# Will this change to a Trainium2 kernel pass its check?

The kernel runs 3 model parts in a row (f5, fnetb, gmlpl) on the 8 cores of one Trainium2 chip. It is written with Tile and Bass and kept as a source tree under src/, which a build step joins into one file. The check builds it, runs it in the instruction-level simulator with the race detector on, and compares the outputs with a reference. The source before the change passes.

## The change

~~~diff
--- a/src/f5/attention.py
+++ b/src/f5/attention.py
@@ -67,11 +67,12 @@
             last = nc.tensor.transpose(out[:, i * 128 : (i + 1) * 128], b.mix[:, 3 * half + i, :], self.consts.eye)
         s.wait(nc.vector, s.up("pe", last))
         self.line = s.up("dve", nc.vector.tensor_copy(b.mixT[:, half * HALF : (half + 1) * HALF], out))
-def attend(nc, arena, b, consts, s):
+def attend(nc, arena, b, consts, s, late):
     at = Attention(nc, arena, b, consts, s)
     ahead = iter([(n, i) for n in range(UNITS) for i in range(3)] + [None] * AHEAD)
     for _ in range(AHEAD):
         at.maximum(*next(ahead))
+    late(nc, arena, s, b)
     for n in range(UNITS):
         at.row(n)
         for i in range(3):
@@ -87,5 +88,5 @@
         at.mix(UNITS - 1, i)
     at.turn(1)
     s.keep(b.q0[:, :], b.q1[:, :], b.k0[:, :], b.k1[:, :], b.v[:, :, :, :], b.pT[:, :, :, :], b.mix[:, :, :], b.mixT[:, :], b.negmax16[:, :], b.rsum[:, :, :],
-           consts.all[:, :], *arena.banks(*range(8)), by="pe act dve")
+           consts.all[:, :], *arena.banks(*range(8)), by="pe act dve pool")
 
--- a/src/f5/project.py
+++ b/src/f5/project.py
@@ -39,39 +39,33 @@
         for k in range(KD):
             last = nc.tensor.matmul(out[:, i * 128 : (i + 1) * 128], b.hT[:, k, a * 128 : (a + 1) * 128], b.wv[:, k, :], start=k == 0, stop=k == KD - 1)
     return s.up("pe", last)
-def keep_values(nc, arena, s, b, marks):
-    for g in range(2):
-        dst = b.v[:, 3 * g : 3 * g + 3, :, 0:E]
-        src = arena.bank(6 + g, 384).rearrange("p (i h e) -> p i h e", i=3, h=2)
-        bv = b.bv[:, :].rearrange("p (h e) -> p h e", h=2).unsqueeze(1).broadcast_to([128, 3, 2, E])
-        s.wait(nc.vector, marks[g])
-        last = s.up("dve", nc.vector.tensor_tensor(dst, src, bv, ALU.add))
-    return last
-def raw(nc, arena, s, b, cols, done):
-    return [s.up("act", activate(nc, arena, s, b, cols, part, h, done)) for part in range(2) for h in range(2)]
-def activate(nc, arena, s, b, cols, part, h, done):
+def keep_values(nc, arena, s, b, g, mark=None):
+    dst = b.v[:, 3 * g : 3 * g + 3, :, 0:E]
+    src = arena.bank(6 + g, 384).rearrange("p (i h e) -> p i h e", i=3, h=2)
+    bv = b.bv[:, :].rearrange("p (h e) -> p h e", h=2).unsqueeze(1).broadcast_to([128, 3, 2, E])
+    s.wait(nc.vector, mark)
+    return s.up("dve", nc.vector.tensor_tensor(dst, src, bv, ALU.add))
+def raw(nc, arena, s, b, cols, part, h, done):
     dst, bias = ((b.qraw, "b_q"), (b.kraw, "b_k"))[part]
     s.wait(nc.scalar, done[2 * part + h])
-    return nc.scalar.activation(dst[:, h * HALF : (h + 1) * HALF], arena.bank(2 * part + h, HALF), ACTF.Identity, bias=cols.col(bias), scale=1.0)
-def swap(nc, arena, s, b, consts, made, part, free):
-    src, done = (b.qraw, b.kraw)[part], []
-    for h in range(2):
-        s.wait(nc.tensor, made[2 * part + h], free[h])
-        out = arena.bank((4, 0)[part] + h, HALF)
-        done.append(s.up("pe", nc.tensor.matmul(out, consts.swap, src[:, h * HALF : (h + 1) * HALF], start=True, stop=True)))
-    return done
-def rotate(nc, arena, s, b, swapped, part):
+    ins = nc.scalar.activation(dst[:, h * HALF : (h + 1) * HALF], arena.bank(2 * part + h, HALF), ACTF.Identity, bias=cols.col(bias), scale=1.0)
+    return s.up("act", ins)
+def swap(nc, arena, s, b, consts, part, h, made, free=None):
+    src = (b.qraw, b.kraw)[part]
+    s.wait(nc.tensor, made, free)
+    return s.up("pe", nc.tensor.matmul(arena.bank((4, 2)[part] + h, HALF), consts.swap, src[:, h * HALF : (h + 1) * HALF], start=True, stop=True))
+def sine(nc, arena, s, b, part, h, mark):
+    tmp, at = (b.rot, b.rot2)[part], slice(h * HALF, (h + 1) * HALF)
+    s.wait(nc.vector, mark)
+    return s.up("dve", nc.vector.tensor_tensor(tmp[:, at], arena.bank((4, 2)[part] + h, HALF), b.sinT[:, at], ALU.mult))
+def rotated(nc, s, b, part, at, mark):
     src, tmp = ((b.qraw, b.rot), (b.kraw, b.rot2))[part]
-    for h in range(2):
-        at = slice(h * HALF, (h + 1) * HALF)
-        s.wait(nc.vector, swapped[h])
-        sine = s.up("dve", nc.vector.tensor_tensor(tmp[:, at], arena.bank((4, 0)[part] + h, HALF), b.sinT[:, at], ALU.mult))
-    turned = s.up("dve", nc.vector.tensor_tensor(src[:, :], src[:, :], b.cosT[:, :], ALU.mult))
+    turned = s.up("dve", nc.vector.tensor_tensor(src[:, at], src[:, at], b.cosT[:, at], ALU.mult))
     dsts = ((b.q0, b.q1), (b.k0, b.k1))[part]
     for engine in (nc.vector, nc.gpsimd):
-        s.wait(engine, sine, turned)
-    s.up("dve", nc.vector.tensor_tensor(dsts[0][0:E, :], tmp[0:E, :], src[0:E, :], ALU.add))
-    s.up("pool", nc.gpsimd.tensor_tensor(dsts[1][E:, :], tmp[E:, :], src[E:, :], ALU.add))
+        s.wait(engine, mark, turned)
+    s.up("pool", nc.gpsimd.tensor_tensor(dsts[1][E:, at], tmp[E:, at], src[E:, at], ALU.add))
+    return s.up("dve", nc.vector.tensor_tensor(dsts[0][0:E, at], tmp[0:E, at], src[0:E, at], ALU.add))
 def prepare(nc, s, b):
     fills = ((b.v[:, :, :, E : E + 1], 1.0), (b.q0[E:, :], 0.0), (b.k0[E:, :], 0.0), (b.k0[E : E + 1, :], 1.0),
              (b.q1[0:E, :], 0.0), (b.k1[0:E, :], 0.0), (b.k1[0:1, :], 1.0))
@@ -81,18 +75,24 @@
     prepare(nc, s, b)
     marks = hidden(nc, arena, s, b, stream)
     done = queries_and_keys(nc, arena, s, b, marks)
-    made = raw(nc, arena, s, b, cols, done)
-    first = values(nc, arena, s, b, marks, 0)
-    q = swap(nc, arena, s, b, consts, made, 0, marks[4:6])
-    second = values(nc, arena, s, b, marks, 1)
-    k = swap(nc, arena, s, b, consts, made, 1, made[0:2])
-    s.wait(nc.tensor, made[3])
-    s.up("pe", warm(nc, arena, consts, 2, WARM_ROPE))
-    rotate(nc, arena, s, b, q, 0)
-    rotate(nc, arena, s, b, k, 1)
-    s.wait(nc.tensor, keep_values(nc, arena, s, b, (first, second)))
-    modulate.turn_gates(nc, s, b, consts, arena.bank(6, 128, rows=48))
-    s.keep(b.hT[:, :, :], b.wq[:, :, :], b.wk[:, :, :], b.wv[:, :, :], b.qraw[:, :], b.kraw[:, :], b.rot[:, :], b.rot2[:, :], b.q0[:, :], b.q1[:, :], b.k0[:, :], b.k1[:, :],
-           b.v[:, :, :, :], by="pe act dve pool")
+    k_raw = [raw(nc, arena, s, b, cols, 1, h, done) for h in range(2)]
+    q_raw = [raw(nc, arena, s, b, cols, 0, h, done) for h in range(2)]
+    gates = modulate.turn_gates(nc, s, b, consts, arena.bank(5, 128, rows=48))
+    values(nc, arena, s, b, marks, 0)
+    k = [swap(nc, arena, s, b, consts, 1, h, k_raw[h]) for h in range(2)]
+    q = [swap(nc, arena, s, b, consts, 0, h, q_raw[h], (None, gates)[h]) for h in range(2)]
+    v = values(nc, arena, s, b, marks, 1)
+    warm(nc, arena, consts, 0, WARM_ROPE)
+    sine(nc, arena, s, b, 1, 0, k[0])
+    rotated(nc, s, b, 1, slice(0, T), sine(nc, arena, s, b, 1, 1, k[1]))
+    rotated(nc, s, b, 0, slice(0, HALF), sine(nc, arena, s, b, 0, 0, q[0]))
+    sine(nc, arena, s, b, 0, 1, q[1])
+    keep_values(nc, arena, s, b, 1, v)
+    s.keep(b.hT[:, :, :], b.wq[:, :, :], b.wk[:, :, :], b.wv[:, :, :], b.qraw[:, :], b.kraw[:, :], b.rot[:, :], b.rot2[:, :], b.q0[:, :], b.q1[:, :],
+           b.k0[:, :], b.k1[:, :], b.v[:, :, :, :], by="pe act dve pool")
     s.keep(b.mod[:, :, :], b.cosT[:, :], b.sinT[:, :], b.bv[:, :], cols.cols[:, :], consts.all[:, :], consts.raw[:, :], *arena.banks(*range(8)), by="pe act dve")
+def late(nc, arena, s, b):
+    rotated(nc, s, b, 0, slice(HALF, T), None)
+    keep_values(nc, arena, s, b, 0)
+    s.keep(b.qraw[:, :], b.rot[:, :], b.cosT[:, :], b.bv[:, :], by="dve pool")
 
--- a/src/schedule.py
+++ b/src/schedule.py
@@ -35,9 +35,8 @@
     stream.load([w_mod[0], x[2], w_mod[1]])
     stream.load([(dst[:, :, :], chunks(ins["f5_w_" + n])) for n, dst in (("q", b.wq), ("k", b.wk), ("v", b.wv))])
     stream.load([(b.bv[:, :], ins["f5_b_v"].partition_broadcast(128)), *consts.late(nc)])
-def own_loads(stream, b, f, ins, me):
-    stream.together([(b.x_own[BLOCK * i : BLOCK * (i + 1), :], ins["f5_x"][bass.ds(me * BLOCK + 256 * (2 - i), BLOCK), :]) for i in range(3)])
-    stream.together(loads.token_tables(f, ins, me, 2 * (me // 2) + (me + 1) % 2))
+def own_rows(b, ins, me):
+    return [(b.x_own[BLOCK * i : BLOCK * (i + 1), :], ins["f5_x"][bass.ds(me * BLOCK + 256 * (2 - i), BLOCK), :]) for i in range(3)]
 def blocks_of(out, rows, n):
     return [(out[256 * (n - 1 - k) : 256 * (n - k), :].rearrange("(c i) d -> c i d", i=BLOCK), rows[:, BLOCK * k : BLOCK * (k + 1), :]) for k in range(n)]
 def gmlp_loads(stream, g, own, ins, me):
@@ -88,11 +87,12 @@
             stream.together([(b.rows[0:1, n * D : (n + 1) * D], ins[w].unsqueeze(0)) for n, w in enumerate(("f5_b_o", "f5_b_down"))])
             modulate.gates(nc, b, scratch)
             me = nc.sync.partition_id()
-            own_loads(stream, b, f, ins, me)
+            stream.together(own_rows(b, ins, me))
+            with sections.open("attention", "pe act dve pool") as s:
+                attention.attend(nc, arena, b, consts, s, project.late)
+            stream.together(loads.token_tables(f, ins, me, 2 * (me // 2) + (me + 1) % 2))
             stream.hold()
             stream.load(b.w_down.loads(ins["f5_w_down"]) + weights[0][0:1])
-            with sections.open("attention", "pe act dve") as s:
-                attention.attend(nc, arena, b, consts, s)
             with sections.open("tables", "pe act pool") as s:
                 tables.turn(nc, arena, s, f, consts, 6)
             keep_warm(nc, arena, sections, consts, 4, WARM_MIX)
~~~

## Review

The diff rewrites part of project.py: banks for the swaps move from 4, 5, 0, 1 to 4, 5, 2, 3, and half of the query rotation and one value group move into attention. From the hunk at project.py line 39, which banks, tiles and marks do hidden, queries_and_keys and values use?

~~~text
$ cat -n src/f5/project.py | sed -n '1,80p'
1	from concourse import mybir
2	from src.f5 import modulate
3	from src.common.warm import warm
4	from src.f5.config import E, KD, KT, T, WARM_ROPE
5	from src.f5.rope import by_position, by_row
6	ALU, ACTF = mybir.AluOpType, mybir.ActivationFunctionType
7	HALF = T // 2
8	BY_ACT = (1, 4, 6)
9	def hidden(nc, arena, s, b, stream):
10	    ready = modulate.one_plus(nc, s, b)
11	    s.wait(nc.vector, ready)
12	    stream.step(nc.vector)
13	    s.wait(nc.scalar, ready)
14	    mod, marks = modulate.flat(b), []
15	    for k in range(KD):
16	        dst, src = by_position(b.hT[:, k, :]), by_row(arena.bank16(k, T))
17	        shift, scale = mod[:, k : k + 1], mod[:, 8 + k : 9 + k]
18	        if k in BY_ACT:
19	            marks.append(s.up("act", nc.scalar.activation(dst, src, ACTF.Identity, bias=shift, scale=scale)))
20	        else:
21	            marks.append(s.up("dve", nc.vector.tensor_scalar(dst, src, scale, shift, ALU.mult, ALU.add)))
22	    return marks
23	def queries_and_keys(nc, arena, s, b, marks):
24	    s.wait(nc.tensor, *marks[0:4])
25	    done = []
26	    for k in range(KD):
27	        s.wait(nc.tensor, marks[k])
28	        for part in range(2):
29	            for h in range(2):
30	                ins = nc.tensor.matmul(arena.bank(2 * part + h, HALF), (b.wq, b.wk)[part][:, k, :], b.hT[:, k, h * HALF : (h + 1) * HALF], start=k == 0, stop=k == KD - 1)
31	                if k == KD - 1:
32	                    done.append(s.up("pe", ins))
33	    return done
34	def values(nc, arena, s, b, marks, g):
35	    out = arena.bank(6 + g, 384)
36	    s.wait(nc.tensor, marks[6 + g])
37	    for i in range(3):
38	        a = 3 * g + i
39	        for k in range(KD):
40	            last = nc.tensor.matmul(out[:, i * 128 : (i + 1) * 128], b.hT[:, k, a * 128 : (a + 1) * 128], b.wv[:, k, :], start=k == 0, stop=k == KD - 1)
41	    return s.up("pe", last)
42	def keep_values(nc, arena, s, b, marks):
43	    for g in range(2):
44	        dst = b.v[:, 3 * g : 3 * g + 3, :, 0:E]
45	        src = arena.bank(6 + g, 384).rearrange("p (i h e) -> p i h e", i=3, h=2)
46	        bv = b.bv[:, :].rearrange("p (h e) -> p h e", h=2).unsqueeze(1).broadcast_to([128, 3, 2, E])
47	        s.wait(nc.vector, marks[g])
48	        last = s.up("dve", nc.vector.tensor_tensor(dst, src, bv, ALU.add))
49	    return last
50	def raw(nc, arena, s, b, cols, done):
51	    return [s.up("act", activate(nc, arena, s, b, cols, part, h, done)) for part in range(2) for h in range(2)]
52	def activate(nc, arena, s, b, cols, part, h, done):
53	    dst, bias = ((b.qraw, "b_q"), (b.kraw, "b_k"))[part]
54	    s.wait(nc.scalar, done[2 * part + h])
55	    return nc.scalar.activation(dst[:, h * HALF : (h + 1) * HALF], arena.bank(2 * part + h, HALF), ACTF.Identity, bias=cols.col(bias), scale=1.0)
56	def swap(nc, arena, s, b, consts, made, part, free):
57	    src, done = (b.qraw, b.kraw)[part], []
58	    for h in range(2):
59	        s.wait(nc.tensor, made[2 * part + h], free[h])
60	        out = arena.bank((4, 0)[part] + h, HALF)
61	        done.append(s.up("pe", nc.tensor.matmul(out, consts.swap, src[:, h * HALF : (h + 1) * HALF], start=True, stop=True)))
62	    return done
63	def rotate(nc, arena, s, b, swapped, part):
64	    src, tmp = ((b.qraw, b.rot), (b.kraw, b.rot2))[part]
65	    for h in range(2):
66	        at = slice(h * HALF, (h + 1) * HALF)
67	        s.wait(nc.vector, swapped[h])
68	        sine = s.up("dve", nc.vector.tensor_tensor(tmp[:, at], arena.bank((4, 0)[part] + h, HALF), b.sinT[:, at], ALU.mult))
69	    turned = s.up("dve", nc.vector.tensor_tensor(src[:, :], src[:, :], b.cosT[:, :], ALU.mult))
70	    dsts = ((b.q0, b.q1), (b.k0, b.k1))[part]
71	    for engine in (nc.vector, nc.gpsimd):
72	        s.wait(engine, sine, turned)
73	    s.up("dve", nc.vector.tensor_tensor(dsts[0][0:E, :], tmp[0:E, :], src[0:E, :], ALU.add))
74	    s.up("pool", nc.gpsimd.tensor_tensor(dsts[1][E:, :], tmp[E:, :], src[E:, :], ALU.add))
75	def prepare(nc, s, b):
76	    fills = ((b.v[:, :, :, E : E + 1], 1.0), (b.q0[E:, :], 0.0), (b.k0[E:, :], 0.0), (b.k0[E : E + 1, :], 1.0),
77	             (b.q1[0:E, :], 0.0), (b.k1[0:E, :], 0.0), (b.k1[0:1, :], 1.0))
78	    for dst, value in fills:
79	        s.wait(nc.gpsimd, s.up("pool", nc.gpsimd.memset(dst, value)))
80	def run(nc, arena, s, b, cols, consts, stream):
~~~

project.py showed queries_and_keys waiting on each mark of hidden on the tensor engine, so banks 0 to 7 carry bank16 data until there, and values using banks 6 and 7. The attention hunk puts late after AHEAD calls of maximum. Which query columns, banks and waits do maximum, row and mix use in attention.py, and what is AHEAD?

~~~text
$ cat -n src/f5/attention.py | sed -n '1,80p'
1	from concourse import mybir
2	from src.f5.config import E, KT, SCALE, T
3	ALU, ACTF, AX = mybir.AluOpType, mybir.ActivationFunctionType, mybir.AxisListType
4	HALF = T // 2
5	UNITS = 4
6	AHEAD = 4
7	class Attention:
8	    def __init__(self, nc, arena, b, consts, s):
9	        self.nc, self.arena, self.b, self.consts, self.s = nc, arena, b, consts, s
10	        self.top, self.spent, self.made, self.eaten = [], [], [], []
11	        self.line = self.mixed = None
12	    def operands(self, n):
13	        b, h = self.b, n % 2
14	        return ((b.q0, b.k0), (b.q1, b.k1))[h] + ((E, 0)[h],)
15	    def maximum(self, n, i):
16	        nc, s, b, (q, k, _) = self.nc, self.s, self.b, self.operands(n)
17	        m, a = len(self.top), 3 * (n // 2) + i
18	        out = self.arena.bank(2 * (m % 2), T)
19	        if m >= 2:
20	            s.wait(nc.tensor, self.top[m - 2])
21	        for at, size in ((0, 512), (512, 256)):
22	            last = nc.tensor.matmul(out[:, at : at + size], q[:, a * 128 : (a + 1) * 128], k[:, at : at + size], start=True, stop=True)
23	        s.wait(nc.vector, s.up("pe", last))
24	        self.top.append(s.up("dve", nc.vector.tensor_reduce(b.negmax16[:, m : m + 1], out, AX.X, ALU.max, negate=True)))
25	    def row(self, n):
26	        nc, s, b, (q, _, row) = self.nc, self.s, self.b, self.operands(n)
27	        line = self.arena.bank(7, HALF)[row : row + 1, :]
28	        s.wait(nc.tensor, self.line)
29	        s.wait(nc.tensor, self.top[3 * n + 2])
30	        for i in range(3):
31	            last = nc.tensor.matmul(line[:, i * 128 : (i + 1) * 128], b.negmax16[:, 3 * n + i : 3 * n + i + 1], self.consts.eye, start=True, stop=True)
32	        s.wait(nc.scalar, s.up("pe", last))
33	        half = n // 2
34	        self.line = s.up("act", nc.scalar.copy(q[row : row + 1, half * HALF : (half + 1) * HALF], line))
35	    def weight(self, n, a):
36	        nc, s, b, (q, k, _) = self.nc, self.s, self.b, self.operands(n)
37	        w, half = len(self.spent), n // 2
38	        out = self.arena.bank(4 + w % 2, HALF)
39	        if a == 0:
40	            s.wait(nc.tensor, self.line)
41	        if w >= 2:
42	            s.wait(nc.tensor, self.spent[w - 2])
43	        s.wait(nc.scalar, s.up("pe", nc.tensor.matmul(out, k[:, a * 128 : (a + 1) * 128], q[:, half * HALF : (half + 1) * HALF], start=True, stop=True)))
44	        if a == 0 and n >= 2:
45	            s.wait(nc.scalar, self.eaten[n - 2])
46	        self.spent.append(s.up("act", nc.scalar.activation(b.pT[:, n % 2, a, :], out, ACTF.Exp, scale=SCALE)))
47	    def mix(self, n, i):
48	        nc, s, b, h, half = self.nc, self.s, self.b, n % 2, n // 2
49	        out = self.arena.bank(6, 3 * (E + 1))
50	        if i == 0:
51	            s.wait(nc.tensor, self.spent[6 * n + 5], self.mixed)
52	        for a in range(KT):
53	            last = nc.tensor.matmul(out[:, i * (E + 1) : (i + 1) * (E + 1)], b.pT[:, n % 2, a, i * 128 : (i + 1) * 128], b.v[:, a, h, :], start=a == 0, stop=a == KT - 1)
54	        if i < 2:
55	            return
56	        self.eaten.append(s.up("pe", last))
57	        o = out.rearrange("p (i e) -> p i e", i=3)
58	        s.wait(nc.vector, self.eaten[n])
59	        s.wait(nc.vector, s.up("dve", nc.vector.reciprocal(b.rsum[:, :, :], o[:, :, E : E + 1])))
60	        dst = b.mix[:, 3 * half : 3 * half + 3, h * E : (h + 1) * E]
61	        self.mixed = s.up("dve", nc.vector.tensor_tensor(dst, o[:, :, 0:E], b.rsum[:, :, :].broadcast_to([128, 3, E]), ALU.mult))
62	    def turn(self, half):
63	        nc, s, b = self.nc, self.s, self.b
64	        out = self.arena.bank16(7, HALF)
65	        s.wait(nc.tensor, self.mixed, self.line)
66	        for i in range(3):
67	            last = nc.tensor.transpose(out[:, i * 128 : (i + 1) * 128], b.mix[:, 3 * half + i, :], self.consts.eye)
68	        s.wait(nc.vector, s.up("pe", last))
69	        self.line = s.up("dve", nc.vector.tensor_copy(b.mixT[:, half * HALF : (half + 1) * HALF], out))
70	def attend(nc, arena, b, consts, s):
71	    at = Attention(nc, arena, b, consts, s)
72	    ahead = iter([(n, i) for n in range(UNITS) for i in range(3)] + [None] * AHEAD)
73	    for _ in range(AHEAD):
74	        at.maximum(*next(ahead))
75	    for n in range(UNITS):
76	        at.row(n)
77	        for i in range(3):
78	            at.weight(n, 2 * i)
79	            at.weight(n, 2 * i + 1)
80	            if n:
~~~

attention.py showed AHEAD is 4, so maxima 0 to 3 read query blocks 0 to 2, in the first half; maximum(3, 0) reads q1 columns from 384, whose upper rows late writes on gpsimd with a dropped mark. That is a first open hazard. From sections.open, s.up, s.wait and s.keep in the diff: where are they defined?

~~~text
$ grep -rnE 'def (open|up|wait|keep|hold|together|step|turn_gates|late|token_tables|warm|keep_warm|bank|bank16|banks)\b|(T|E|D|KT|KD|WARM_ROPE|BLOCK) = |sections\.open|import sections|Sections\(' src
src/gmlpl/config.py:2:MINE = FF // 8
src/gmlpl/config.py:3:KD, KF, KT = D // 128, MINE // 128, T // 128
src/schedule.py:22:ORDERED = (mybir.EngineType.PE, mybir.EngineType.Activation, mybir.EngineType.DVE, mybir.EngineType.Pool, mybir.EngineType.SP)
src/schedule.py:70:    sections, stream = Sections(tc), Stream(tc)
src/schedule.py:78:            with sections.open("front", "pe act dve pool") as s:
src/schedule.py:85:            with sections.open("project", "pe act dve pool") as s:
src/schedule.py:94:            with sections.open("attention", "pe act dve") as s:
src/schedule.py:96:            with sections.open("tables", "pe act pool") as s:
src/schedule.py:101:            with sections.open("tail", "pe act dve pool") as s:
src/schedule.py:104:            with sections.open("vectors0", "pe act") as s:
src/schedule.py:119:                with sections.open(f"fnet{i}", "pe act dve pool") as s:
src/schedule.py:126:                    with sections.open("between", "dve pool") as s:
src/schedule.py:129:                with sections.open("residual", "pool") as s:
src/schedule.py:131:                with sections.open("vectors1", "pe act") as s:
src/schedule.py:138:            with sections.open("own", "dve pool") as s:
src/schedule.py:142:        with sections.open("wpos", "pe dve pool") as s:
src/schedule.py:145:            with sections.open("project", "pe act dve") as s:
src/schedule.py:149:            with sections.open("gate", "pe act dve pool") as s:
src/schedule.py:155:            with sections.open("total", "pe act dve") as s:
src/common/warm.py:1:def warm(nc, arena, consts, bank, n, cols=400, at=0):
src/common/warm.py:6:def keep_warm(nc, arena, sections, consts, bank, n, **where):
src/common/warm.py:9:    with sections.open("warm", "pe") as s:
src/common/section.py:6:    def up(self, line, ins, *final):
src/common/section.py:14:    def wait(self, engine, *marks):
src/common/section.py:18:    def keep(self, *tensors, by):
src/common/section.py:32:    def open(self, name, lines):
src/common/arena.py:26:    def bank(self, b, cols=BANK, rows=128, at=0):
src/common/arena.py:29:    def bank16(self, b, cols=2 * BANK, rows=128, at=0):
src/common/arena.py:32:    def banks(self, *numbers):
src/common/stream.py:14:    def together(self, loads, queue=None):
src/common/stream.py:21:    def step(self, engine):
src/common/stream.py:24:    def hold(self, ahead=1):
src/common/consts.py:36:    def late(self, nc):
src/common/exchange.py:5:NODE = 128
src/fnetb/config.py:5:HALF_D = D // 2
src/fnetb/config.py:6:WARM_NORM, WARM_END = 14, (66, 66)
src/fnetb/ffn.py:4:def up(nc, arena, s, f, cols, i, marks):
src/fnetb/loads.py:3:def token_tables(f, ins, pid, sibling):
src/build.py:14:NAME = (SRC / "NAME").read_text().strip()
src/build.py:155:LOADED = {}
(50 lines in all)
~~~

The grep placed Section in src/common/section.py, with open at line 32, and the attention section at schedule.py line 94. Reading section.py: what do up, wait and keep emit, and does a dropped mark have any effect inside the section?

~~~text
$ cat -n src/common/section.py | sed -n '1,60p'
1	from contextlib import contextmanager
2	LINES = ("pe", "act", "dve", "pool", "dma")
3	class Section:
4	    def __init__(self, sems):
5	        self.sems, self.count, self.done, self.kept = sems, dict.fromkeys(sems, 0), {}, []
6	    def up(self, line, ins, *final):
7	        step = 16 if line == "dma" else 1
8	        self.count[line] += step
9	        ins.then_inc(self.sems[line], step)
10	        mark = (self.sems[line], self.count[line])
11	        if final:
12	            self.done.setdefault(mark, []).extend(final)
13	        return mark
14	    def wait(self, engine, *marks):
15	        for mark in marks:
16	            if mark is not None:
17	                engine.wait_ge(*mark)
18	    def keep(self, *tensors, by):
19	        self.kept.append((tensors, by))
20	    def close(self):
21	        for line, n in self.count.items():
22	            if n:
23	                self.done.setdefault((self.sems[line], n), [])
24	        for tensors, by in self.kept:
25	            for line in by.split():
26	                self.done[(self.sems[line], self.count[line])].extend(tensors)
27	class Sections:
28	    def __init__(self, tc):
29	        self.tc, self.turn = tc, dict.fromkeys(LINES, 0)
30	        self.sems = {line: [tc.alloc_semaphore(f"{line}_{i}") for i in range(2)] for line in LINES}
31	    @contextmanager
32	    def open(self, name, lines):
33	        sems = {}
34	        for line in lines.split():
35	            sems[line] = self.sems[line][self.turn[line] % 2]
36	            self.turn[line] += 1
37	        s = Section(sems)
38	        with self.tc.tile_critical(name=name, done=s.done):
39	            yield s
40	            s.close()
~~~

Still to be settled beside the section rules: the diff leaves own rows ahead of attention, and moves token_tables, a hold and the w_down load behind it, in schedule.py. From the hunk at line 88, which loads, tables and holds stand around the attention section?

~~~text
$ cat -n src/schedule.py | sed -n '20,99p'
20	from src.gmlpl.config import MINE, WARM_PARTS
21	from src.gmlpl.plan import Buffers as GmlpBuffers
22	ORDERED = (mybir.EngineType.PE, mybir.EngineType.Activation, mybir.EngineType.DVE, mybir.EngineType.Pool, mybir.EngineType.SP)
23	K = 1024
24	ZONES = dict(ffn=(0, 64 * K), fnet=(64 * K, 54 * K), proj=(118 * K, 16 * K), front=(134 * K, 49 * K), f5=(183 * K, 15 * K + 512), small=(198 * K + 512, 512), const=(199 * K, 5 * K), ct=(204 * K, 2 * K), act=(158 * K, 25 * K))
25	def first_loads(nc, stream, b, early, cols, consts, ins):
26	    x = [(dst, chunks(ins["f5_x"][256 * (2 - i) : 256 * (3 - i), :])) for i, dst in enumerate(b.x.all())]
27	    cs = [(b.cs[:, i, 2 * a : 2 * a + 2, :], chunks(ins["f5_" + n][256 * (2 - a) : 256 * (3 - a), :])) for i, n in enumerate(("cos", "sin")) for a in range(3)]
28	    names = [("b_q", "f5_b_q"), ("b_k", "f5_b_k")] + [(f"{v}_a{i}", f"fnetb_{v}_a{i}") for i in (0, 1) for v in "gb"] + [("g_g", "gmlpl_g_a0"), ("g_b", "gmlpl_b_a0")]
29	    names += [("b_up", "f5_b_up"), ("b_up0", "fnetb_b_m0up"), ("b_up1", "fnetb_b_m1up")]
30	    stream.load([*consts.early(nc), x[0], x[1]])
31	    stream.together([early.load("cond", ins["f5_cond"][0, :]), early.load("b_mod", ins["f5_b_mod"])], nc.scalar)
32	    stream.together(cs)
33	    stream.together([cols.load(name, ins[src]) for name, src in names], nc.scalar)
34	    w_mod = b.w_mod.loads(ins["f5_w_mod"])
35	    stream.load([w_mod[0], x[2], w_mod[1]])
36	    stream.load([(dst[:, :, :], chunks(ins["f5_w_" + n])) for n, dst in (("q", b.wq), ("k", b.wk), ("v", b.wv))])
37	    stream.load([(b.bv[:, :], ins["f5_b_v"].partition_broadcast(128)), *consts.late(nc)])
38	def own_loads(stream, b, f, ins, me):
39	    stream.together([(b.x_own[BLOCK * i : BLOCK * (i + 1), :], ins["f5_x"][bass.ds(me * BLOCK + 256 * (2 - i), BLOCK), :]) for i in range(3)])
40	    stream.together(loads.token_tables(f, ins, me, 2 * (me // 2) + (me + 1) % 2))
41	def blocks_of(out, rows, n):
42	    return [(out[256 * (n - 1 - k) : 256 * (n - k), :].rearrange("(c i) d -> c i d", i=BLOCK), rows[:, BLOCK * k : BLOCK * (k + 1), :]) for k in range(n)]
43	def gmlp_loads(stream, g, own, ins, me):
44	    w = ins["gmlpl_w_in0"]
45	    for row in (g.bv, g.bpos, g.bout):
46	        stream.tc.nc.gpsimd.memset(row[:, :], 0.0)
47	    wp = ins["gmlpl_w_pos0"].rearrange("(c u q) t -> u c q t", c=8, u=2)
48	    bp = ins["gmlpl_b_pos0"].rearrange("(c u q) o -> o u c q", c=8, u=2)
49	    stream.together([(g.wp_rows[:, u, :], wp[u]) for u in range(2)])
50	    stream.load([(g.w_v[:, :, :], chunks(w[:, bass.ds(me * MINE + 3072, MINE)])), (g.w_u[:, :, :], chunks(w[:, bass.ds(me * MINE, MINE)]))])
51	    stream.load([(g.bv[0:1, :], ins["gmlpl_b_in0"][bass.ds(me * MINE + 3072, MINE)].unsqueeze(0))])
52	    stream.load([own.load("b_u", ins["gmlpl_b_in0"][bass.ds(me * MINE, MINE)])])
53	    stream.load([(dst[:, :], ins["gmlpl_" + n].partition_broadcast(128)) for n, dst in (("g_s0", g.gs), ("b_s0", g.bs))])
54	    stream.together([(g.bpos[0:1, u * 128 : (u + 1) * 128], bp[:, u]) for u in range(2)])
55	    stream.load([(g.w_out[:, :, :], chunks(ins["gmlpl_w_out0"])), (g.bout[0:1, :], ins["gmlpl_b_out0"].unsqueeze(0))])
56	def run(tc, ins, outs):
57	    nc = tc.nc
58	    ins = {k: v[(slice(None),) * len(v.shape)] for k, v in ins.items()}
59	    outs = [v[:, :] for v in outs]
60	    arena = Arena(nc, 206 * K)
61	    const = Region(*ZONES["const"])
62	    consts = Consts(arena, const)
63	    early = Columns(arena, const, "early", [("cond", 8), ("b_mod", 6)])
64	    parts = [("b_q", 1), ("b_k", 1)] + [(f"{v}_a{i}", 6) for i in (0, 1) for v in "gb"]
65	    cols = Columns(arena, const, "vectors", parts + [("g_g", 8), ("g_b", 8), ("b_up", 16), ("b_up0", 12), ("b_up1", 12)])
66	    own = Columns(arena, const, "own", [("b_u", 3)])
67	    b = Buffers(arena, ZONES)
68	    f = FnetBuffers(arena, ZONES)
69	    g = GmlpBuffers(arena, ZONES, 36 * K)
70	    sections, stream = Sections(tc), Stream(tc)
71	    scratch = nc.dram_tensor("gate_rows", [48, 128], F32)
72	    y0 = nc.dram_tensor("y0_rows", [CORES, OWN, D], BF16)
73	    y1 = nc.dram_tensor("y1_rows", [CORES, 64, 768], BF16)
74	    weights = [loads.weights(f, ins, i) for i in range(2)]
75	    with tc.manual_schedule(engines=set(ORDERED)):
76	        first_loads(nc, stream, b, early, cols, consts, ins)
77	        with open_to(tc, b.mod[:, :, :]) as cc:
78	            with sections.open("front", "pe act dve pool") as s:
79	                front.run(nc, arena, s, b, consts, early, cols)
80	            gather_columns(cc, b.mod, b.mod_own)
81	            keep_warm(nc, arena, sections, consts, 7, WARM_MOD, cols=128, at=384)
82	        with open_to(tc, b.mixR[:, :, :]) as cc:
83	            stream.hold()
84	            stream.load(b.w_o.loads(ins["f5_w_o"]) + b.w_up.loads(ins["f5_w_up"]))
85	            with sections.open("project", "pe act dve pool") as s:
86	                project.run(nc, arena, s, b, cols, consts, stream)
87	            nc.gpsimd.memset(b.rows[:, :], 0.0)
88	            stream.together([(b.rows[0:1, n * D : (n + 1) * D], ins[w].unsqueeze(0)) for n, w in enumerate(("f5_b_o", "f5_b_down"))])
89	            modulate.gates(nc, b, scratch)
90	            me = nc.sync.partition_id()
91	            own_loads(stream, b, f, ins, me)
92	            stream.hold()
93	            stream.load(b.w_down.loads(ins["f5_w_down"]) + weights[0][0:1])
94	            with sections.open("attention", "pe act dve") as s:
95	                attention.attend(nc, arena, b, consts, s)
96	            with sections.open("tables", "pe act pool") as s:
97	                tables.turn(nc, arena, s, f, consts, 6)
98	            keep_warm(nc, arena, sections, consts, 4, WARM_MIX)
99	            scatter_columns(cc, b.mixR, b.mixT)
~~~

section.py showed up as a bare increment and wait as an explicit wait_ge. schedule.py showed x_own, rows, w_down and token tables near attention, and zones by byte. From the diff's cosT, bv, qraw, rot and x_own: where is each placed, and which other tiles are named against them?

~~~text
$ grep -rnE 'x_own|cosT|sinT|qraw|kraw|\brot2?\b|negmax16|\bbv\b|w_down|self\.rows|def __init__|def weights|def token_tables|mixR|self\.pT|self\.q[01]' src/f5
src/f5/tail.py:10:    s.keep(b.mixR[:, :, :], *b.w_up.all(), *b.w_down.all(), b.rows[:, :], b.x1[:, :], b.xn1[:, :], b.h2T[:, :, :], b.hidT[:, :, :],
src/f5/tail.py:11:           b.x_own[:, :], b.gates[:, :, :], b.mod[:, :, :], cols.cols[:, :], consts.all[:, :], consts.ones[:, :], *arena.banks(*range(8)), by="pe act dve")
src/f5/project.py:46:        bv = b.bv[:, :].rearrange("p (h e) -> p h e", h=2).unsqueeze(1).broadcast_to([128, 3, 2, E])
src/f5/project.py:48:        last = s.up("dve", nc.vector.tensor_tensor(dst, src, bv, ALU.add))
src/f5/project.py:53:    dst, bias = ((b.qraw, "b_q"), (b.kraw, "b_k"))[part]
src/f5/project.py:57:    src, done = (b.qraw, b.kraw)[part], []
src/f5/project.py:64:    src, tmp = ((b.qraw, b.rot), (b.kraw, b.rot2))[part]
src/f5/project.py:68:        sine = s.up("dve", nc.vector.tensor_tensor(tmp[:, at], arena.bank((4, 0)[part] + h, HALF), b.sinT[:, at], ALU.mult))
src/f5/project.py:69:    turned = s.up("dve", nc.vector.tensor_tensor(src[:, :], src[:, :], b.cosT[:, :], ALU.mult))
src/f5/project.py:95:    s.keep(b.hT[:, :, :], b.wq[:, :, :], b.wk[:, :, :], b.wv[:, :, :], b.qraw[:, :], b.kraw[:, :], b.rot[:, :], b.rot2[:, :], b.q0[:, :], b.q1[:, :], b.k0[:, :], b.k1[:, :],
src/f5/project.py:97:    s.keep(b.mod[:, :, :], b.cosT[:, :], b.sinT[:, :], b.bv[:, :], cols.cols[:, :], consts.all[:, :], consts.raw[:, :], *arena.banks(*range(8)), by="pe act dve")
src/f5/rope.py:17:    for t, (two, dst) in enumerate(((b.cos2, b.cosT), (b.sin2, b.sinT))):
src/f5/plan.py:5:    def __init__(self, arena, zones):
src/f5/plan.py:13:        self.w_down = Rows(arena, region, "f5_w_down", [128, KF, D], 4)
src/f5/plan.py:20:        lay(rest(front), qraw=([128, T], BF16), kraw=([128, T], BF16), rot=([128, T], BF16), rot2=([128, T], BF16),
src/f5/plan.py:23:            mix=([128, KT, 128], BF16), mixT=([128, T], BF16), mixR=([128, KD, OWN], BF16))
src/f5/plan.py:27:        lay(Region(*zones["f5"]), cs=([128, 2, KT, 32], BF16), cosT=([128, T], BF16), sinT=([128, T], BF16), bv=([128, 128], BF16),
src/f5/plan.py:28:            x_own=([OWN, D], BF16), gates=([OWN, 2, D], F32),
src/f5/plan.py:31:            rstd=([128, KT, 1], F32), negmax16=([128, 2 * KT], BF16), rsum=([128, 3, 1], F32))
src/f5/attention.py:8:    def __init__(self, nc, arena, b, consts, s):
src/f5/attention.py:24:        self.top.append(s.up("dve", nc.vector.tensor_reduce(b.negmax16[:, m : m + 1], out, AX.X, ALU.max, negate=True)))
src/f5/attention.py:31:            last = nc.tensor.matmul(line[:, i * 128 : (i + 1) * 128], b.negmax16[:, 3 * n + i : 3 * n + i + 1], self.consts.eye, start=True, stop=True)
src/f5/attention.py:89:    s.keep(b.q0[:, :], b.q1[:, :], b.k0[:, :], b.k1[:, :], b.v[:, :, :, :], b.pT[:, :, :, :], b.mix[:, :, :], b.mixT[:, :], b.negmax16[:, :], b.rsum[:, :, :],
src/f5/ffn.py:34:        ins = rows_times(nc, out, slice(first, last), lambda k: b.hidT[:, k, :], lambda k: b.w_down[k], KF, bias, consts.ones, wait)
src/f5/ln1.py:5:    def __init__(self, nc, arena, s, b, consts):
src/f5/oproj.py:19:        halves.append(s.up("pe", rows_times(nc, out, at, lambda k: b.mixR[:, k, :], lambda k: b.w_o[k], KD, b.rows[:, 0:D], consts.ones), *(b.w_o.all() if h else ())))
src/f5/oproj.py:27:        marks.append(gated(nc, s, b.x1[:, at], arena.bank(h, 512, rows=OWN), b.gates[:, 0, at], b.x_own[:, at]))
~~~

The grep pointed to plan.py lines 20 to 31: qraw and rot lie in rest(front), while cosT, bv, x_own and gates lie in the f5 zone. Does pT, mix, w_down or another tile written before or during attention share bytes with qraw, rot, cosT or bv in that plan?

~~~text
$ cat -n src/f5/plan.py | sed -n '1,40p'
1	from src.common.arena import BF16, F32, Region
2	from src.common.pieces import Cols, Rows
3	from src.f5.config import D, E, FF, KD, KF, KT, OWN, T
4	class Buffers:
5	    def __init__(self, arena, zones):
6	        def lay(region, **tensors):
7	            for name, (shape, dtype) in tensors.items():
8	                setattr(self, name, arena.place("f5_" + name, region.take(shape, dtype), shape, dtype))
9	        def rest(region):
10	            return Region(region.next, region.end - region.next)
11	        region = Region(*zones["ffn"])
12	        self.w_up = Cols(arena, region, "f5_w_up", [128, KD, FF], 4)
13	        self.w_down = Rows(arena, region, "f5_w_down", [128, KF, D], 4)
14	        self.w_o = Rows(arena, Region(*zones["proj"]), "f5_w_o", [128, KD, D], 2)
15	        front = Region(*zones["front"])
16	        lay(front, wq=([128, KD, 128], BF16), wk=([128, KD, 128], BF16), wv=([128, KD, 128], BF16), hT=([128, KD, T], BF16))
17	        region = rest(front)
18	        self.x = Rows(arena, region, "f5_x", [128, KT, D], 3)
19	        self.w_mod = Rows(arena, region, "f5_w_mod", [128, KD, 768], 2)
20	        lay(rest(front), qraw=([128, T], BF16), kraw=([128, T], BF16), rot=([128, T], BF16), rot2=([128, T], BF16),
21	            q0=([128, T], BF16), q1=([128, T], BF16), k0=([128, T], BF16), k1=([128, T], BF16),
22	            v=([128, KT, 2, E + 1], BF16), pT=([128, 2, KT, T // 2], BF16),
23	            mix=([128, KT, 128], BF16), mixT=([128, T], BF16), mixR=([128, KD, OWN], BF16))
24	        lay(rest(front), hidT=([128, KF, OWN], BF16), y=([OWN, 768], BF16), y_rest=([OWN, 256], BF16))
25	        lay(Region(*zones["front"]), rows=([128, 2 * D], BF16), x1=([OWN, D], F32), xn1=([OWN, D], BF16), h2T=([128, KD, OWN], BF16))
26	        lay(Region(zones["fnet"][0] + 4096, 3072), cos2=([128, KT, 128], BF16), sin2=([128, KT, 128], BF16))
27	        lay(Region(*zones["f5"]), cs=([128, 2, KT, 32], BF16), cosT=([128, T], BF16), sinT=([128, T], BF16), bv=([128, 128], BF16),
28	            x_own=([OWN, D], BF16), gates=([OWN, 2, D], F32),
29	            nbias=([128, KT, 1], F32), mod_own=([128, 6], F32), mod=([128, 8, 6], F32), modT=([48, 128], F32),
30	            silu=([128, 8], F32), silu16=([128, 8], BF16), stats=([128, KT, 2, 6], F32), mv=([128, KT, 2], F32),
31	            rstd=([128, KT, 1], F32), negmax16=([128, 2 * KT], BF16), rsum=([128, 3, 1], F32))
~~~

The second open matter beside the placement is the attention loop itself: the listing of attention.py stopped at line 80. From the attend hunk, in what order do maximum, mix and turn follow late, and does any wait there name the pool mark of late?

~~~text
$ cat -n src/f5/attention.py | sed -n '70,92p'
70	def attend(nc, arena, b, consts, s):
71	    at = Attention(nc, arena, b, consts, s)
72	    ahead = iter([(n, i) for n in range(UNITS) for i in range(3)] + [None] * AHEAD)
73	    for _ in range(AHEAD):
74	        at.maximum(*next(ahead))
75	    for n in range(UNITS):
76	        at.row(n)
77	        for i in range(3):
78	            at.weight(n, 2 * i)
79	            at.weight(n, 2 * i + 1)
80	            if n:
81	                at.mix(n - 1, i)
82	            maximum = next(ahead)
83	            if maximum:
84	                at.maximum(*maximum)
85	    at.turn(0)
86	    for i in range(3):
87	        at.mix(UNITS - 1, i)
88	    at.turn(1)
89	    s.keep(b.q0[:, :], b.q1[:, :], b.k0[:, :], b.k1[:, :], b.v[:, :, :, :], b.pT[:, :, :, :], b.mix[:, :, :], b.mixT[:, :], b.negmax16[:, :], b.rsum[:, :, :],
90	           consts.all[:, :], *arena.banks(*range(8)), by="pe act dve")
~~~

attention.py lines 70 to 88 hold no wait on a pool mark, and plan.py lays cosT, sinT, bv and x_own one after another in the f5 zone. Sections.open hands over through tile_critical with done. From that call: does Tile order instructions inside such a block?

~~~text
$ grep -rnE tile_critical docs
(library or docs, not printed)
~~~

One hazard is settled only in another file: the diff now uses the result of turn_gates as a mark and gives it bank 5 between the raw activations and the first swap. From modulate.turn_gates in the diff: what does it wait for, which engine reads the bank, and what does it return?

~~~text
$ grep -rnE . src/f5/modulate.py
1:from concourse import mybir
2:from src.f5.config import KD
3:ALU, ACTF = mybir.AluOpType, mybir.ActivationFunctionType
4:def silu_cond(nc, s, b, cols):
5:    cond = cols.col("cond", 0, KD)
6:    s.wait(nc.scalar, cols.ready)
7:    s.wait(nc.vector, s.up("act", nc.scalar.activation(b.silu[:, :], cond, ACTF.Tanh, scale=0.5)))
8:    s.wait(nc.vector, s.up("dve", nc.vector.tensor_scalar(b.silu[:, :], b.silu[:, :], 1.0, 0.5, ALU.add, ALU.mult)))
9:    return s.up("dve", nc.vector.tensor_tensor(b.silu16[:, :], b.silu[:, :], cond, ALU.mult))
10:def product(nc, s, b, out, half):
11:    first = half * KD // 2
12:    for j in range(6):
13:        for k in range(first, first + KD // 2):
14:            last = nc.tensor.matmul(out[:, j : j + 1], b.w_mod[k][:, j * 128 : (j + 1) * 128], b.silu16[:, k : k + 1], start=k == first, stop=k == first + KD // 2 - 1)
15:    return s.up("pe", last)
16:def own(nc, s, b, outs, marks, bias):
17:    s.wait(nc.vector, marks[0])
18:    s.wait(nc.vector, s.up("dve", nc.vector.tensor_tensor(b.mod_own[:, :], outs[0], bias, ALU.add)))
19:    s.wait(nc.vector, marks[1])
20:    return s.up("dve", nc.vector.tensor_tensor(b.mod_own[:, :], outs[1], b.mod_own[:, :], ALU.add), b.mod_own[:, :])
21:def flat(b):
22:    return b.mod[:, :, :].rearrange("p r c -> p (r c)")
23:def one_plus(nc, s, b):
24:    pair = b.mod[:, :, :].rearrange("p r c -> p (r c)").rearrange("p (m k) -> p m k", k=KD)
25:    for m in (1, 4):
26:        last = s.up("dve", nc.vector.tensor_scalar_add(pair[:, m, :], pair[:, m, :], 1.0))
27:    return last
28:def turn_gates(nc, s, b, consts, out):
29:    s.wait(nc.vector, s.up("pe", nc.tensor.transpose(out, flat(b), consts.eye32)))
30:    return s.up("dve", nc.vector.tensor_copy(b.modT[:, :], out), b.modT[:, :])
31:def gates(nc, b, scratch):
32:    nc.sync.dma_start(out=scratch[:, :], in_=b.modT[:, :])
33:    for i, m in enumerate((2, 5)):
34:        row = scratch[8 * m : 8 * m + 8, :].rearrange("k p -> (k p)")
35:        nc.sync.dma_start(out=b.gates[:, i, :], in_=row.partition_broadcast(b.gates.shape[0]))
~~~

turn_gates runs transpose, then a waiting vector copy, and returns its dve mark, which gates the swap into bank 5. The docs grep pointed to 02-tile.md lines 118 to 140; by line 118, Tile does not make one instruction of a critical body wait for another. What do lines 116 to 165 require of semaphores, entry waits and the done marks?

~~~text
$ cat -n docs/trainium-docs/programming-models/02-tile.md | sed -n '116,170p'
(library or docs, not printed)
~~~

02-tile.md line 169 leaves the order of a body's instructions among themselves to the kernel, so the pool write in late stays unordered. One matter is open: the moved loads. In stream.py, do together, hold and load add waits that the token tables, moved behind attention, could block?

~~~text
$ cat -n src/common/stream.py | sed -n '1,50p'
1	RING = 8
2	class Stream:
3	    def __init__(self, tc):
4	        self.tc, self.n = tc, 0
5	        self.ring = [tc.alloc_semaphore(f"load_{i}") for i in range(RING)]
6	        self.pace, self.steps = tc.alloc_semaphore("pace"), 0
7	    def load(self, loads, queue=None):
8	        queue = queue or self.tc.nc.sync
9	        for dst, src in loads:
10	            sem = self.ring[self.n % RING]
11	            with self.tc.tile_critical(name=f"load_{self.n}", done={(sem, 16): [dst.tensor.ap()]}):
12	                queue.dma_start(out=dst, in_=src).then_inc(sem, 16)
13	            self.n += 1
14	    def together(self, loads, queue=None):
15	        sem = self.ring[self.n % RING]
16	        whole = {dst.tensor.name: dst.tensor.ap() for dst, _ in loads}
17	        with self.tc.tile_critical(name=f"load_{self.n}", done={(sem, 16 * len(loads)): list(whole.values())}):
18	            for dst, src in loads:
19	                (queue or self.tc.nc.sync).dma_start(out=dst, in_=src).then_inc(sem, 16)
20	        self.n += 1
21	    def step(self, engine):
22	        engine.nop().then_inc(self.pace, 1)
23	        self.steps += 1
24	    def hold(self, ahead=1):
25	        with self.tc.tile_critical(name=f"hold_{self.steps + ahead}", done={}):
26	            self.tc.nc.sync.wait_ge(self.pace, self.steps + ahead)
27	def chunks(w):
28	    return w.rearrange("(k p) n -> p k n", p=128)
~~~

stream.py lines 14 to 26 showed that together adds no pace wait, while hold parks only the sync engine; token_tables still comes before that hold, and attend issues nothing on sync. The step that meets the second hold was not printed. Does the check report the unordered pool write of q1?

## Verdict

1. The change splits the rotations, moves swaps to other banks, and puts the second-half query rotation and value group 0 into attention after four maxima.
2. Before, the gpsimd write of q1 ended in the project section. Its keep listed q1 for pool, so Tile made the tensor engine's reads in attention wait.
3. Now late writes q1[E:, HALF:T] on gpsimd inside attention. rotated drops the pool mark. section.py lines 6 to 17 add no wait by themselves, and by 02-tile.md line 118 Tile does not make one instruction of a body wait for another. attention.py lines 15 to 88 wait on pe, act and dve marks. maximum(3, 0) has m = 3 * 3 + 0 = 9 and a = 3, so it reads q1 columns 384 to 511 in every row after waiting for top[7], a dve mark. The pool write is unordered with that read, so it races.
4. The dve half of late is covered: m = 6 waits for top[4], issued on dve after late, before maximum(2, 0) reads q0. mix(0, 0) follows m = 6, so v group 0 and bank 6 are covered.
5. Swap banks: 2 and 3 wait for k_raw, 4 is covered by the hidden marks, and 5 waits for gates.
6. plan.py lines 20 to 28 place qraw and rot in the front zone, and cosT, bv and x_own in the f5 zone. Placement of the token tables and the step behind the second hold stay open, but attention needs no sync instruction, so a deadlock weighs less.
7. The race in step 3 weighs most.

Forecast: data race.

## The check

~~~text
tile_stack_f5_fnetb_gmlpl.py: 40 modules, 1332 lines
E   concourse.bass_interp.WorkerRaceCondition: Worker process crashed during simulation: 1 (exit code 1), 2 (exit code 1), 3 (exit code 1), 4 (exit code 1), 5 (exit code 1), 6 (exit code 1), 7 (exit code 1), 8 (exit code 1)
E   Worker 1 raised bass_rust.RaceCondition: Single-core race (core 0)
E   READ(timed_kernel/f5_q1_131) without proper synchronization with prior op WRITE(timed_kernel/f5_q1_131) which is Pool instruction #26, but this READ is only synchronized with Pool instructions through #24.
E   Prior Instruction I-873 :  PL TensorTensor wait:S[Pool_88]>=1 out=[dt.bfloat16@timed_kernel/f5_q1_131_set+49536:[[768, 64], [1, 384]]] in=[dt.bfloat16@timed_kernel/f5_rot_128_set+49536:[[768, 64], [1, 384]], dt.bfloat16@timed_kernel/f5_qraw_126_set+49536:[[768, 64], [1, 384]]] op=AluOpType.add  update:S[pool_0]++1 layer=timed_kernel
E   Current Instruction I-986 :  PE Matmult wait:S[dve_0]>=49 out=[dt.float32@banks1_set:[[1024, 128], [1, 512]]] in=[dt.bfloat16@timed_kernel/f5_k1_133_set:[[768, 128], [1, 512]], dt.bfloat16@timed_kernel/f5_q1_131_set+384:[[768, 128], [1, 128]]] start_tensor_calc=True stop_tensor_calc=True tile_size=(128, 128) tile_position=(0, 0)  layer=timed_kernel
E   Prior WRITE AP: PhysicalAccessPattern(ap=[[768, 64], [1, 384]], offset=49536, dtype=dt.bfloat16, dynamic_ap_info=None, memref='timed_kernel/f5_q1_131', memsetref='timed_kernel/f5_q1_131_set', shape_register=None, bass_ap=None)
E   Current READ AP: PhysicalAccessPattern(ap=[[768, 128], [1, 128]], offset=384, dtype=dt.bfloat16, dynamic_ap_info=None, memref='timed_kernel/f5_q1_131', memsetref='timed_kernel/f5_q1_131_set', shape_register=None, bass_ap=None)
E   Shadow view of prior WRITE:522
E   Shadow view of current READ:273
E   Prior Instruction Traceback:
E     File "test_sim_stack_f5_fnetb_gmlpl.py", line 1161, in test_tile_stack_f5_fnetb_gmlpl
E       _rtest()
E     File "test_sim_stack_f5_fnetb_gmlpl.py", line 867, in test_tile_stack_f5_fnetb_gmlpl
E       _ret = tile_stack_f5_fnetb_gmlpl_kernel(tc, ins, outs)
E     File "src/main.py:15, in tile_stack_f5_fnetb_gmlpl_kernel
E       schedule__run(tc, ins, outs)
E     File "src/schedule.py:92, in schedule__run
E       f5_attention__attend(nc, arena, b, consts, s, f5_project__late)
E     File "src/f5/attention.py:75, in f5_attention__attend
E       late(nc, arena, s, b)
E     File "src/f5/project.py:95, in f5_project__late
E       f5_project__rotated(nc, s, b, 0, slice(f5_project__HALF, f5_config__T), None)
E     File "src/f5/project.py:67, in f5_project__rotated
E       s.up("pool", nc.gpsimd.tensor_tensor(dsts[1][f5_config__E:, at], tmp[f5_config__E:, at], src[f5_config__E:, at], f5_project__ALU.add))
E   Current Instruction Traceback:
E     File "test_sim_stack_f5_fnetb_gmlpl.py", line 1161, in test_tile_stack_f5_fnetb_gmlpl
E       _rtest()
E     File "test_sim_stack_f5_fnetb_gmlpl.py", line 867, in test_tile_stack_f5_fnetb_gmlpl
E       _ret = tile_stack_f5_fnetb_gmlpl_kernel(tc, ins, outs)
E     File "src/main.py:15, in tile_stack_f5_fnetb_gmlpl_kernel
E       schedule__run(tc, ins, outs)
E     File "src/schedule.py:92, in schedule__run
E       f5_attention__attend(nc, arena, b, consts, s, f5_project__late)
E     File "src/f5/attention.py:85, in f5_attention__attend
E       at.maximum(*maximum)
E     File "src/f5/attention.py:22, in maximum
E       last = nc.tensor.matmul(out[:, at : at + size], q[:, a * 128 : (a + 1) * 128], k[:, at : at + size], start=True, stop=True)
E   caused by RuntimeError: in instruction I-986: OpDebugInfo(OpDebugInfoData { op_name: None, tensorizer_id: None, filename: Some("tile_stack_f5_fnetb_gmlpl.py"), lineno: Some(376), bass_funcname: Some("f5_attention__Attention.maximum"), kernel_name: Some("test_tile_stack_f5_fnetb_gmlpl:timed_kernel"), 
E   (The other workers' errors are in this exception's `raised`, and on stderr.)
1 failed
~~~

## Finding the cause

The check does report it: the tensor engine read of q1 at column 384 in maximum is synchronized with Pool instructions through 24, and the write in rotated, called from late, is Pool instruction 26. How do rotated and late stand in the changed project.py, and can the pool mark be returned from them?

~~~text
$ cat -n src/f5/project.py | sed -n '42,98p'
42	def keep_values(nc, arena, s, b, g, mark=None):
43	    dst = b.v[:, 3 * g : 3 * g + 3, :, 0:E]
44	    src = arena.bank(6 + g, 384).rearrange("p (i h e) -> p i h e", i=3, h=2)
45	    bv = b.bv[:, :].rearrange("p (h e) -> p h e", h=2).unsqueeze(1).broadcast_to([128, 3, 2, E])
46	    s.wait(nc.vector, mark)
47	    return s.up("dve", nc.vector.tensor_tensor(dst, src, bv, ALU.add))
48	def raw(nc, arena, s, b, cols, part, h, done):
49	    dst, bias = ((b.qraw, "b_q"), (b.kraw, "b_k"))[part]
50	    s.wait(nc.scalar, done[2 * part + h])
51	    ins = nc.scalar.activation(dst[:, h * HALF : (h + 1) * HALF], arena.bank(2 * part + h, HALF), ACTF.Identity, bias=cols.col(bias), scale=1.0)
52	    return s.up("act", ins)
53	def swap(nc, arena, s, b, consts, part, h, made, free=None):
54	    src = (b.qraw, b.kraw)[part]
55	    s.wait(nc.tensor, made, free)
56	    return s.up("pe", nc.tensor.matmul(arena.bank((4, 2)[part] + h, HALF), consts.swap, src[:, h * HALF : (h + 1) * HALF], start=True, stop=True))
57	def sine(nc, arena, s, b, part, h, mark):
58	    tmp, at = (b.rot, b.rot2)[part], slice(h * HALF, (h + 1) * HALF)
59	    s.wait(nc.vector, mark)
60	    return s.up("dve", nc.vector.tensor_tensor(tmp[:, at], arena.bank((4, 2)[part] + h, HALF), b.sinT[:, at], ALU.mult))
61	def rotated(nc, s, b, part, at, mark):
62	    src, tmp = ((b.qraw, b.rot), (b.kraw, b.rot2))[part]
63	    turned = s.up("dve", nc.vector.tensor_tensor(src[:, at], src[:, at], b.cosT[:, at], ALU.mult))
64	    dsts = ((b.q0, b.q1), (b.k0, b.k1))[part]
65	    for engine in (nc.vector, nc.gpsimd):
66	        s.wait(engine, mark, turned)
67	    s.up("pool", nc.gpsimd.tensor_tensor(dsts[1][E:, at], tmp[E:, at], src[E:, at], ALU.add))
68	    return s.up("dve", nc.vector.tensor_tensor(dsts[0][0:E, at], tmp[0:E, at], src[0:E, at], ALU.add))
69	def prepare(nc, s, b):
70	    fills = ((b.v[:, :, :, E : E + 1], 1.0), (b.q0[E:, :], 0.0), (b.k0[E:, :], 0.0), (b.k0[E : E + 1, :], 1.0),
71	             (b.q1[0:E, :], 0.0), (b.k1[0:E, :], 0.0), (b.k1[0:1, :], 1.0))
72	    for dst, value in fills:
73	        s.wait(nc.gpsimd, s.up("pool", nc.gpsimd.memset(dst, value)))
74	def run(nc, arena, s, b, cols, consts, stream):
75	    prepare(nc, s, b)
76	    marks = hidden(nc, arena, s, b, stream)
77	    done = queries_and_keys(nc, arena, s, b, marks)
78	    k_raw = [raw(nc, arena, s, b, cols, 1, h, done) for h in range(2)]
79	    q_raw = [raw(nc, arena, s, b, cols, 0, h, done) for h in range(2)]
80	    gates = modulate.turn_gates(nc, s, b, consts, arena.bank(5, 128, rows=48))
81	    values(nc, arena, s, b, marks, 0)
82	    k = [swap(nc, arena, s, b, consts, 1, h, k_raw[h]) for h in range(2)]
83	    q = [swap(nc, arena, s, b, consts, 0, h, q_raw[h], (None, gates)[h]) for h in range(2)]
84	    v = values(nc, arena, s, b, marks, 1)
85	    warm(nc, arena, consts, 0, WARM_ROPE)
86	    sine(nc, arena, s, b, 1, 0, k[0])
87	    rotated(nc, s, b, 1, slice(0, T), sine(nc, arena, s, b, 1, 1, k[1]))
88	    rotated(nc, s, b, 0, slice(0, HALF), sine(nc, arena, s, b, 0, 0, q[0]))
89	    sine(nc, arena, s, b, 0, 1, q[1])
90	    keep_values(nc, arena, s, b, 1, v)
91	    s.keep(b.hT[:, :, :], b.wq[:, :, :], b.wk[:, :, :], b.wv[:, :, :], b.qraw[:, :], b.kraw[:, :], b.rot[:, :], b.rot2[:, :], b.q0[:, :], b.q1[:, :],
92	           b.k0[:, :], b.k1[:, :], b.v[:, :, :, :], by="pe act dve pool")
93	    s.keep(b.mod[:, :, :], b.cosT[:, :], b.sinT[:, :], b.bv[:, :], cols.cols[:, :], consts.all[:, :], consts.raw[:, :], *arena.banks(*range(8)), by="pe act dve")
94	def late(nc, arena, s, b):
95	    rotated(nc, s, b, 0, slice(HALF, T), None)
96	    keep_values(nc, arena, s, b, 0)
97	    s.keep(b.qraw[:, :], b.rot[:, :], b.cosT[:, :], b.bv[:, :], by="dve pool")
~~~

project.py lines 67 and 68 showed rotated dropping the pool mark and returning the dve mark, which lines 87, 88 and 95 do not use; late returns nothing. The patch returns the pool mark instead and lets maximum(3, 0) wait for it. Does the check pass with that one wait on the tensor engine?

The message names a race on q1: the PE matmul in maximum (attention.py line 22, reached from line 85) reads 128 columns at offset 384 in every row, while Pool instruction 26, the add at project.py line 67 called from late at line 95, writes the upper rows from offset 49536, which is 64 * 768 + 384. The reader is synchronized with Pool instructions through 24. The change moved that add from the project section, whose keep listed q1 by pool, into the attention section, the same body as the read, where Tile does not make one instruction wait for another. rotated increments pool_0 but drops the mark, and the matmul waits for dve_0 >= 49, which says nothing of pool. maximum(3, 0), with a = 3, is the first reader of those columns through q1.

~~~diff
--- a/src/f5/attention.py
+++ b/src/f5/attention.py
@@ -8,7 +8,7 @@
     def __init__(self, nc, arena, b, consts, s):
         self.nc, self.arena, self.b, self.consts, self.s = nc, arena, b, consts, s
         self.top, self.spent, self.made, self.eaten = [], [], [], []
-        self.line = self.mixed = None
+        self.line = self.mixed = self.turned = None
     def operands(self, n):
         b, h = self.b, n % 2
         return ((b.q0, b.k0), (b.q1, b.k1))[h] + ((E, 0)[h],)
@@ -18,6 +18,8 @@
         out = self.arena.bank(2 * (m % 2), T)
         if m >= 2:
             s.wait(nc.tensor, self.top[m - 2])
+        if (n, i) == (3, 0):
+            s.wait(nc.tensor, self.turned)
         for at, size in ((0, 512), (512, 256)):
             last = nc.tensor.matmul(out[:, at : at + size], q[:, a * 128 : (a + 1) * 128], k[:, at : at + size], start=True, stop=True)
         s.wait(nc.vector, s.up("pe", last))
@@ -72,7 +74,7 @@
     ahead = iter([(n, i) for n in range(UNITS) for i in range(3)] + [None] * AHEAD)
     for _ in range(AHEAD):
         at.maximum(*next(ahead))
-    late(nc, arena, s, b)
+    at.turned = late(nc, arena, s, b)
     for n in range(UNITS):
         at.row(n)
         for i in range(3):
--- a/src/f5/project.py
+++ b/src/f5/project.py
@@ -64,8 +64,8 @@
     dsts = ((b.q0, b.q1), (b.k0, b.k1))[part]
     for engine in (nc.vector, nc.gpsimd):
         s.wait(engine, mark, turned)
-    s.up("pool", nc.gpsimd.tensor_tensor(dsts[1][E:, at], tmp[E:, at], src[E:, at], ALU.add))
-    return s.up("dve", nc.vector.tensor_tensor(dsts[0][0:E, at], tmp[0:E, at], src[0:E, at], ALU.add))
+    s.up("dve", nc.vector.tensor_tensor(dsts[0][0:E, at], tmp[0:E, at], src[0:E, at], ALU.add))
+    return s.up("pool", nc.gpsimd.tensor_tensor(dsts[1][E:, at], tmp[E:, at], src[E:, at], ALU.add))
 def prepare(nc, s, b):
     fills = ((b.v[:, :, :, E : E + 1], 1.0), (b.q0[E:, :], 0.0), (b.k0[E:, :], 0.0), (b.k0[E : E + 1, :], 1.0),
              (b.q1[0:E, :], 0.0), (b.k1[0:E, :], 0.0), (b.k1[0:1, :], 1.0))
@@ -92,7 +92,8 @@
            b.k0[:, :], b.k1[:, :], b.v[:, :, :, :], by="pe act dve pool")
     s.keep(b.mod[:, :, :], b.cosT[:, :], b.sinT[:, :], b.bv[:, :], cols.cols[:, :], consts.all[:, :], consts.raw[:, :], *arena.banks(*range(8)), by="pe act dve")
 def late(nc, arena, s, b):
-    rotated(nc, s, b, 0, slice(HALF, T), None)
+    turned = rotated(nc, s, b, 0, slice(HALF, T), None)
     keep_values(nc, arena, s, b, 0)
     s.keep(b.qraw[:, :], b.rot[:, :], b.cosT[:, :], b.bv[:, :], by="dve pool")
+    return turned
 
~~~

The race on q1 should be gone, because the tensor engine waits for the pool mark before maximum(3, 0) and its later reads follow on the same engine. The kernel likely passes, since the dve half of late is ordered by top[4]; the moved loads are the part least verified.

~~~text
tile_stack_f5_fnetb_gmlpl.py: 40 modules, 1335 lines
Relative error of output 0 in the simulator: 2.444e-03
Relative error of output 1 in the simulator: 4.543e-03
Relative error of output 2 in the simulator: 6.082e-03
1 passed
~~~

The fix was run again with one part left out at a time (lines of the changed kernel):
- src/f5/attention.py:11: not needed, the check passes without it.
- src/f5/attention.py:21: needed; without it: E   concourse.bass_interp.WorkerRaceCondition: Worker process crashed during simulation: 1 (exit code 1), 2 (exit code 1), 3 (exit code 1), 4 (exit code 1), 5 (exit code 1), 6 (exit code 1), 7 (exit c
- src/f5/attention.py:75: needed; without it: E   AttributeError: 'f5_attention__Attention' object has no attribute 'turned'. Did you mean: 'turn'?
- src/f5/project.py:67: needed; without it: E   concourse.bass_interp.WorkerRaceCondition: Worker process crashed during simulation: 1 (exit code 1), 2 (exit code 1), 3 (exit code 1), 4 (exit code 1), 5 (exit code 1), 6 (exit code 1), 7 (exit c
- src/f5/project.py:95: needed; without it: E   NameError: name 'turned' is not defined
- src/f5/project.py:98: needed; without it: E   concourse.bass_interp.WorkerRaceCondition: Worker process crashed during simulation: 1 (exit code 1), 2 (exit code 1), 3 (exit code 1), 4 (exit code 1), 5 (exit code 1), 6 (exit code 1), 7 (exit c

What is left of the fix, which passes:

~~~diff
--- a/src/f5/attention.py
+++ b/src/f5/attention.py
@@ -18,6 +18,8 @@
         out = self.arena.bank(2 * (m % 2), T)
         if m >= 2:
             s.wait(nc.tensor, self.top[m - 2])
+        if (n, i) == (3, 0):
+            s.wait(nc.tensor, self.turned)
         for at, size in ((0, 512), (512, 256)):
             last = nc.tensor.matmul(out[:, at : at + size], q[:, a * 128 : (a + 1) * 128], k[:, at : at + size], start=True, stop=True)
         s.wait(nc.vector, s.up("pe", last))
@@ -72,7 +74,7 @@
     ahead = iter([(n, i) for n in range(UNITS) for i in range(3)] + [None] * AHEAD)
     for _ in range(AHEAD):
         at.maximum(*next(ahead))
-    late(nc, arena, s, b)
+    at.turned = late(nc, arena, s, b)
     for n in range(UNITS):
         at.row(n)
         for i in range(3):
--- a/src/f5/project.py
+++ b/src/f5/project.py
@@ -64,8 +64,8 @@
     dsts = ((b.q0, b.q1), (b.k0, b.k1))[part]
     for engine in (nc.vector, nc.gpsimd):
         s.wait(engine, mark, turned)
-    s.up("pool", nc.gpsimd.tensor_tensor(dsts[1][E:, at], tmp[E:, at], src[E:, at], ALU.add))
-    return s.up("dve", nc.vector.tensor_tensor(dsts[0][0:E, at], tmp[0:E, at], src[0:E, at], ALU.add))
+    s.up("dve", nc.vector.tensor_tensor(dsts[0][0:E, at], tmp[0:E, at], src[0:E, at], ALU.add))
+    return s.up("pool", nc.gpsimd.tensor_tensor(dsts[1][E:, at], tmp[E:, at], src[E:, at], ALU.add))
 def prepare(nc, s, b):
     fills = ((b.v[:, :, :, E : E + 1], 1.0), (b.q0[E:, :], 0.0), (b.k0[E:, :], 0.0), (b.k0[E : E + 1, :], 1.0),
              (b.q1[0:E, :], 0.0), (b.k1[0:E, :], 0.0), (b.k1[0:1, :], 1.0))
@@ -92,7 +92,8 @@
            b.k0[:, :], b.k1[:, :], b.v[:, :, :, :], by="pe act dve pool")
     s.keep(b.mod[:, :, :], b.cosT[:, :], b.sinT[:, :], b.bv[:, :], cols.cols[:, :], consts.all[:, :], consts.raw[:, :], *arena.banks(*range(8)), by="pe act dve")
 def late(nc, arena, s, b):
-    rotated(nc, s, b, 0, slice(HALF, T), None)
+    turned = rotated(nc, s, b, 0, slice(HALF, T), None)
     keep_values(nc, arena, s, b, 0)
     s.keep(b.qraw[:, :], b.rot[:, :], b.cosT[:, :], b.bv[:, :], by="dve pool")
+    return turned
 
~~~

## Why

The change moves the gpsimd add that fills q1[E:, HALF:T] from the project section into the attention section: late calls rotated in src/f5/project.py, which increments pool_0 but drops the mark. In src/f5/attention.py, maximum(3, 0) reads q1 from column 384. The failing run raised RaceCondition for this pair: the matmul, printed with a wait on dve_0 at 49, was synchronized with Pool instructions through 24, while the write was number 26. The patched version passed; leaving out the wait in maximum brought a race condition back.

For the upper rows of q1, what held was a section boundary with q1 kept by pool, as before the change, or a tensor-engine wait on the pool mark; what failed was the gpsimd write and the tensor-engine read of the same columns in one section without that wait.

Read before the verdict: src/f5/project.py:1-80, src/f5/attention.py:1-80, src/common/section.py:1-60, src/schedule.py:20-99, src/f5/plan.py:1-40, src/f5/attention.py:70-92, docs/trainium-docs/programming-models/02-tile.md:116-170, src/common/stream.py:1-50.
